# Will this change to a Trainium2 kernel pass its check?

The kernel runs 4 model parts in a row (aimv2, gmlpb, mamba370, rnnt) on the 8 cores of one Trainium2 chip. It is written with Tile and Bass and kept as a source tree under src/, which a build step joins into one file. The check builds it, runs it in the instruction-level simulator with the race detector on, and compares the outputs with a reference. The source before the change passes.

## The change

~~~diff
--- a/src/aimv2/gate_up.py
+++ b/src/aimv2/gate_up.py
@@ -10,7 +10,8 @@
     nc, pe, act, dve = k.nc, k.pe, k.act, k.dve
     h2T, hid = k["h2T"], k["hid"]
     banks = Ring([(k.bank[2 * i], k.bank[2 * i + 1]) for i in range(2)])
-    dve.hold(nc.tensor, ready)
+    for lane, c in ready:
+        lane.hold(nc.tensor, c)
     read, sg_read = {}, {}
     for g, (f0, cnt) in enumerate(HID_GROUPS):
         pair = banks.take(nc.tensor)
--- a/src/aimv2/project.py
+++ b/src/aimv2/project.py
@@ -1,5 +1,5 @@
 from src.common.dims import ABC, ACT, ALU, D
-from src.common.pe import flip, flip_out
+from src.common.pe import flip
 from src.common.norms import rstd
 from src.common.section import finished
 def project(k):
@@ -44,7 +44,8 @@
     for n in range(2):
         dve.hold(nc.tensor, scaled[n])
         view, c = flip(k, k.bank[6 + n], h0[:, 512 * n:512 * n + 512], ABC, 4)
-        last = flip_out(k, h2T[:, 4 * n:4 * n + 4, 0:ABC], view, c)
+        pe.hold(nc.scalar, c)
+        first = act(nc.scalar.copy(h2T[:, 4 * n:4 * n + 4, 0:ABC], view))
     act.hold(nc.vector, ready)
     c = dve(nc.vector.scalar_tensor_tensor(h1[:], x1[:], st[:, 5:6], k["gm_1"][:], ALU.mult, ALU.mult))
     dve.hold(nc.tensor, c)
@@ -53,5 +54,5 @@
     pe.hold(nc.vector, c)
     for n in range(2):
         last = nc.vector.tensor_copy(h2T[:, 4 * n:4 * n + 4, ABC:ABC + D], view[:, :, D * n:D * n + D])
-    return dve(last)
+    return [(act, first), (dve, dve(last))]
 
~~~

## Review

The change moves two PSUM evacuations in src/aimv2/project.py from flip_out to nc.scalar and returns a list of lane and count pairs. This read asks what project does before and after those lines, and which tiles it touches.

~~~text
$ cat -n src/aimv2/project.py | sed -n '1,60p'
1	from src.common.dims import ABC, ACT, ALU, D
2	from src.common.pe import flip, flip_out
3	from src.common.norms import rstd
4	from src.common.section import finished
5	def project(k):
6	    nc, pe, dve = k.nc, k.pe, k.dve
7	    x0, x1 = k["x1_0"], k["x1_1"]
8	    out = []
9	    for n in range(2):
10	        for h in range(8):
11	            k.stream.ready(nc.tensor, f"wo{h // 4}")
12	            last = nc.tensor.matmul(k.bank[n][0:ABC, :], k["recv1a"][:, h, :], k[f"wo{h // 4}"][:, h % 4, 512 * n:512 * n + 512], start=h == 0, stop=h == 7)
13	        pe.hold(nc.vector, pe(last))
14	        cols = slice(512 * n, 512 * n + 512)
15	        out.append(dve(nc.vector.tensor_tensor(x0[:, cols], k.bank[n][0:ABC, :], k["xo_0"][:, cols], ALU.add)))
16	    for h in range(8):
17	        for n in range(2):
18	            last = nc.tensor.matmul(k.bank[2][D * n:D * n + D, :], k["recv1b"][:, h, :], k[f"wo{h // 4}"][:, h % 4, 512 * n:512 * n + 512], start=h == 0, stop=h == 7)
19	    c = pe(last)
20	    for j in range(2):
21	        k.stream.release(f"wo{j}", pe, c)
22	    return out, c
23	def norm(k, added, c):
24	    nc, pe, act, dve, st = k.nc, k.pe, k.act, k.dve, k["stats2"]
25	    x0, x1, h0, h1 = k["x1_0"], k["x1_1"], k["h2_0"], k["h2_1"]
26	    for n in range(2):
27	        dve.hold(nc.scalar, added[n])
28	        cols = slice(512 * n, 512 * n + 512)
29	        act(nc.scalar.activation(h0[:, cols], x0[:, cols], ACT.Square, scale=1 / 32, accum_out=st[0:ABC, n:n + 1]))
30	    act.hold(nc.vector)
31	    total = dve(nc.vector.tensor_tensor(st[0:ABC, 2:3], st[0:ABC, 0:1], st[0:ABC, 1:2], ALU.add))
32	    ready = rstd(k, st[0:ABC, 3:4], st[0:ABC, 2:3], [(dve, total)])
33	    pe.hold(nc.vector, c)
34	    added1 = dve(nc.vector.tensor_tensor(x1[:], k.bank[2][:], k["xo_1"][:], ALU.add))
35	    act.hold(nc.vector, ready)
36	    scaled = [dve(nc.vector.scalar_tensor_tensor(h0[:, 512 * n:512 * n + 512], x0[:, 512 * n:512 * n + 512], st[0:ABC, 3:4], k["gm_0"][:, 512 * n:512 * n + 512],
37	                                                 ALU.mult, ALU.mult)) for n in range(2)]
38	    dve.hold(nc.scalar, added1)
39	    dve_fold = act(nc.scalar.activation(h1[:], x1[:], ACT.Square, scale=1 / 32, accum_out=st[:, 4:5]))
40	    act.hold(nc.tensor, dve_fold)
41	    c = pe(nc.tensor.matmul(k.bank[3][:, 0:1], k["fold"][:], st[:, 4:5], start=True, stop=True))
42	    ready = rstd(k, st[:, 5:6], k.bank[3][:, 0:1], [(pe, c)])
43	    h2T = k["h2T"]
44	    for n in range(2):
45	        dve.hold(nc.tensor, scaled[n])
46	        view, c = flip(k, k.bank[6 + n], h0[:, 512 * n:512 * n + 512], ABC, 4)
47	        last = flip_out(k, h2T[:, 4 * n:4 * n + 4, 0:ABC], view, c)
48	    act.hold(nc.vector, ready)
49	    c = dve(nc.vector.scalar_tensor_tensor(h1[:], x1[:], st[:, 5:6], k["gm_1"][:], ALU.mult, ALU.mult))
50	    dve.hold(nc.tensor, c)
51	    finished(k, ["xo_0", "xo_1", "gm_0", "gm_1"], (dve, c))
52	    view, c = flip(k, k.bank[0], h1[:], 128, 4)
53	    pe.hold(nc.vector, c)
54	    for n in range(2):
55	        last = nc.vector.tensor_copy(h2T[:, 4 * n:4 * n + 4, ABC:ABC + D], view[:, :, D * n:D * n + D])
56	    return dve(last)
~~~

The read showed norm flipping h0 through k.bank[6 + n] and evacuating with flip_out at lines 44 to 47, then h1 through k.bank[0] at line 52. This read asks which engine flip_out uses, what flip waits on, and how hold and the lane counter work.

~~~text
$ cat -n src/common/pe.py | sed -n '1,70p'
1	from src.common.dims import ALU, BF16
2	def mm(k, out, lhsT, rhs, start, stop=False):
3	    return k.nc.tensor.matmul(out, lhsT, rhs, start=start, stop=stop, skip_group_check=True)
4	def flip(k, bank, src, n, tiles, width=128):
5	    step = 1024 // tiles
6	    ps = bank[:].bitcast(BF16).rearrange("p (t n) -> p t n", n=step)
7	    for t in range(tiles):
8	        last = k.nc.tensor.transpose(ps[0:width, t, 0:n], src[:, width * t:width * t + width], k["ident"][0:n, 0:n])
9	    return ps[0:width, :, 0:n], k.pe(last)
10	def flip_out(k, out, view, count, cols=None):
11	    k.pe.hold(k.nc.vector, count)
12	    if cols is None:
13	        return k.dve(k.nc.vector.tensor_copy(out, view))
14	    tiles = view.shape[1]
15	    for t in range(tiles):
16	        c = k.dve(k.nc.vector.tensor_scalar(out[:, t, :], view[:, t, :], cols[:, t:t + 1], cols[:, tiles + t:tiles + t + 1], ALU.mult, ALU.add))
17	    return c
18	class Feed:
19	    def __init__(self, *pieces):
20	        self.queue = list(pieces)
21	    def add(self, *pieces):
22	        self.queue += pieces
23	    def take(self, n=1):
24	        for i in range(n):
25	            while self.queue:
26	                try:
27	                    next(self.queue[0])
28	                    break
29	                except StopIteration:
30	                    self.queue.pop(0)
31	            else:
32	                return i
33	        return n
34	    def drain(self):
35	        while self.take():
36	            pass
37	def warm(k, bank, n, columns=512):
38	    for _ in range(n):
39	        last = k.nc.tensor.matmul(bank[:, 0:columns], k["ones"][:], k["ones"][:, 0:1].to_broadcast([128, columns]), start=True, stop=True)
40	    return k.pe(last)
~~~

The same question needs the definition of the lane and of its hold, plus every place where norm and gate_up are called. This grep asks where those names are defined and used in src/.

~~~text
$ grep -rnE 'class |def hold|def norm|norm\(|gate_up|def __call__|flip_out' src
src/aimv2/norm.py:4:from src.common.pe import flip, flip_out
src/aimv2/norm.py:8:class Norm:
src/aimv2/norm.py:39:            self.drained[i] = (k.dve, flip_out(k, out, self.view, self.turned[i]))
src/aimv2/project.py:2:from src.common.pe import flip, flip_out
src/aimv2/project.py:23:def norm(k, added, c):
src/aimv2/project.py:47:        last = flip_out(k, h2T[:, 4 * n:4 * n + 4, 0:ABC], view, c)
src/aimv2/dense.py:2:from src.aimv2.gate_up import gate_up
src/aimv2/dense.py:22:        ready = norm(k, added, c)
src/aimv2/dense.py:36:        ready = gate_up(k, ready, behind)
src/aimv2/attention.py:9:from src.common.pe import Feed, flip_out, warm
src/aimv2/attention.py:37:                flip_out(k, k["ga"][:].unsqueeze(1), *view)
src/aimv2/scores.py:4:class Scores:
src/aimv2/attend.py:4:class Attend:
src/aimv2/attend.py:38:    def normalize(self, b):
src/aimv2/gate_up.py:9:def gate_up(k, ready, behind):
src/common/kit.py:4:class Banks:
src/common/kit.py:13:class Kit:
src/common/arena.py:12:class Arena:
src/common/stream.py:4:class Stream:
src/common/lanes.py:1:class Lane:
src/common/lanes.py:6:    def __call__(self, inst, by=1):
src/common/lanes.py:12:    def hold(self, engine, count=None):
src/common/lanes.py:17:class Ring:
src/common/vectors.py:4:from src.common.pe import flip, flip_out
src/common/vectors.py:42:    flip_out(k, k["cols"][:].unsqueeze(1), view, c)
src/common/vectors.py:44:    flip_out(k, k["ucols"][:].unsqueeze(1), view, c)
src/common/pe.py:10:def flip_out(k, out, view, count, cols=None):
src/common/pe.py:18:class Feed:
src/gmlpb/dense_in.py:2:from src.common.pe import flip, flip_out
src/gmlpb/dense_in.py:13:def norm_in(k, ready, banks):
src/gmlpb/dense_in.py:20:    return flip_out(k, k["ghT"][:], view, c, column(k, "gmlpb_g_a0", 8))
src/gmlpb/dense_in.py:35:def norm_second(k, done):
src/gmlpb/position.py:13:class Turn:
src/mamba370/mix.py:3:class Mix:
src/mamba370/project.py:13:class Project:
src/mamba370/own.py:2:from src.common.pe import flip, flip_out
src/mamba370/own.py:7:def norm_in(k, ready, bank):
src/mamba370/own.py:15:    return flip_out(k, k["send4"][:], view, c)
src/rnnt/drive.py:2:from src.common.pe import flip, flip_out, mm
src/rnnt/drive.py:8:    dve.hold(nc.tensor, flip_out(k, xT[:], view, c))
(44 lines in all)
~~~

flip_out waits on k.pe and copies on nc.vector with a k.dve tick, flip itself waits on nothing, and norm is called at src/aimv2/dense.py line 22. This read asks what a lane counts and what hold with a count does.

~~~text
$ cat -n src/common/lanes.py | sed -n '1,50p'
1	class Lane:
2	    def __init__(self, tc, name):
3	        self.sem, self.n, self.seen = tc.alloc_semaphore(name), 0, {}
4	    def restart(self):
5	        self.n, self.seen = 0, {}
6	    def __call__(self, inst, by=1):
7	        inst.then_inc(self.sem, by)
8	        self.n += by
9	        return self.n
10	    def dma(self, inst):
11	        return self(inst, 16)
12	    def hold(self, engine, count=None):
13	        count = self.n if count is None else count
14	        if count > self.seen.get(engine.engine, 0):
15	            engine.wait_ge(self.sem, count)
16	            self.seen[engine.engine] = count
17	class Ring:
18	    def __init__(self, items):
19	        self.items, self.turn = list(items), -1
20	        self.credit = [None] * len(self.items)
21	    def take(self, *engines):
22	        self.turn += 1
23	        credit = self.credit[self.turn % len(self.items)]
24	        for lane, count in credit or ():
25	            for engine in engines:
26	                lane.hold(engine, count)
27	        return self.items[self.turn % len(self.items)]
28	    def give(self, *credit):
29	        self.credit[self.turn % len(self.items)] = credit
~~~

norm in src/aimv2/project.py is called only with its result named ready at line 22 of dense.py, and ready goes to gate_up at line 36. This read asks what dense.py does with ready between the two.

~~~text
$ cat -n src/aimv2/dense.py | sed -n '1,80p'
1	from src.aimv2.down import first_out, first_sums
2	from src.aimv2.gate_up import gate_up
3	from src.aimv2.project import norm, project
4	from src.common import vectors
5	from src.common.dims import ACT, GELU, LN_EXP, SILU
6	from src.common.pe import warm
7	from src.common.section import finished, section
8	from src.gmlpb import dense_in
9	from src.gmlpb.loads import constants
10	from src.gmlpb.position import Turn
11	from src.mamba370 import weights
12	ISSUE = {1: "down01", 2: "win1", 3: "win0", 5: "wout1"}
13	def dense(k):
14	    nc = k.nc
15	    with section(k, "aimv2_dense"):
16	        added, c = project(k)
17	        k.pe.hold(nc.sync, c)
18	        rows = constants(k, k.io[0])
19	        k.stream.issue("wpg")
20	        turn = Turn(k)
21	        turn.tiles(k.bank[4:6])
22	        ready = norm(k, added, c)
23	        k.stream.take(nc.vector)
24	        nc.scalar.preload_act_table_set(SILU)
25	        for _ in range(2):
26	            copied = turn.copy(nc.scalar, k.act)
27	        def behind(g):
28	            if g == 0:
29	                vectors.turn(k, k.bank[6:8])
30	            if g in ISSUE:
31	                k.stream.issue(ISSUE[g])
32	            if g == 1:
33	                weights.halves(k)
34	            if 2 <= g <= 4:
35	                weights.fold(k, g - 2)
36	        ready = gate_up(k, ready, behind)
37	        nc.scalar.preload_act_table_set(LN_EXP)
38	        k.act(nc.scalar.activation(k["hf"][:], k["hdt"][:, 1, :], ACT.Exp))
39	        copied[0].hold(nc.tensor, copied[1])
40	        k.dve.hold(nc.tensor, ready)
41	        first_sums(k, 0, k.bank[4])
42	        ready = first_out(k, 0, k.bank[4])
43	        turn.tiles([k.bank[b] for b in (5, 7, 3, 6)])
44	        warm(k, k.bank[0], 4)
45	        ready = dense_in.norm_in(k, ready, [k.bank[4]])
46	        nc.scalar.preload_act_table_set(GELU)
47	        for engine, lane in ((nc.scalar, k.act), (nc.scalar, k.act), (nc.vector, k.dve), (nc.vector, k.dve)):
48	            copied = turn.copy(engine, lane)
49	        k.io[0].hold(nc.tensor, rows)
50	        k.io[0].hold(nc.vector, rows)
51	        done = dense_in.second_half(k, ready, k.bank[0:3])
52	        nc.scalar.preload_act_table_set(LN_EXP)
53	        c = dense_in.norm_second(k, done)
54	        ready = dense_in.rstd_second(k, c)
55	        send = dense_in.scale_second(k, ready)
56	        finished(k, "gvn", (k.dve, send))
57	        nc.scalar.preload_act_table_set(GELU)
58	        banks = [k.bank[b] for b in (3, 6, 7, 5)]
59	        copied[0].hold(nc.tensor, copied[1])
60	        k.act.hold(nc.tensor, done[0])
61	        counts = dense_in.first_half(k, banks)
62	        k.act.hold(nc.tensor, done[2])
63	        turn.tiles(k.bank[0:2])
64	        dense_in.gelu_first(k, counts, banks)
65	        for _ in range(2):
66	            turned = turn.copy(nc.vector, k.dve)
67	        last = warm(k, k.bank[4], 14)
68	        finished(k, ["wposT", "bank0", "bank1"], turned, (k.pe, last))
69	        finished(k, "bank2", (k.act, done[2]), (k.pe, last))
~~~

gate_up is defined at line 9 of src/aimv2/gate_up.py and takes ready. This read asks which banks it writes first, which tiles it reads, and which waits stand before those accesses.

~~~text
$ cat -n src/aimv2/gate_up.py | sed -n '1,60p'
1	from src.aimv2.config import HID_GROUPS
2	from src.common.dims import ACT, ALU, OWN
3	from src.common.lanes import Ring
4	def _weight(k, which, f):
5	    if f < 20:
6	        name = f"{('gate', 'up')[which]}{f // 4}"
7	        return name, k[name][:, :, 128 * (f % 4):128 * (f % 4) + 128]
8	    return "gu5", k["gu5"][:, which, :, 128 * (f - 20):128 * (f - 20) + 128]
9	def gate_up(k, ready, behind):
10	    nc, pe, act, dve = k.nc, k.pe, k.act, k.dve
11	    h2T, hid = k["h2T"], k["hid"]
12	    banks = Ring([(k.bank[2 * i], k.bank[2 * i + 1]) for i in range(2)])
13	    dve.hold(nc.tensor, ready)
14	    read, sg_read = {}, {}
15	    for g, (f0, cnt) in enumerate(HID_GROUPS):
16	        pair = banks.take(nc.tensor)
17	        for which in range(2):
18	            for i in range(cnt):
19	                name, w = _weight(k, which, f0 + i)
20	                k.stream.ready(nc.tensor, name)
21	                for kt in range(8):
22	                    last = nc.tensor.matmul(pair[which][:, OWN * i:OWN * i + OWN], w[:, kt, :], h2T[:, kt, :], start=kt == 0, stop=kt == 7)
23	            c = pe(last)
24	            for i in range(cnt):
25	                f = f0 + i
26	                if f % 4 == 3 and f < 20 or f == 21:
27	                    name, _ = _weight(k, which, f)
28	                    if name != "gu5" or which:
29	                        k.stream.release(name, pe, c)
30	            read[which] = c
31	        sg = k[f"sg{g % 2}"]
32	        view = [p[:, 0:OWN * cnt].rearrange("p (i t) -> p i t", t=OWN) for p in pair]
33	        pe.hold(nc.scalar, read[0])
34	        if g >= 2:
35	            dve.hold(nc.scalar, sg_read[g - 2])
36	        c = act(nc.scalar.activation(sg[:, 0:cnt], view[0], ACT.Silu))
37	        act.hold(nc.vector, c)
38	        pe.hold(nc.vector, read[1])
39	        sg_read[g] = dve(nc.vector.tensor_tensor(hid[:, f0:f0 + cnt], sg[:, 0:cnt], view[1], ALU.mult))
40	        banks.give((act, c), (dve, sg_read[g]))
41	        behind(g)
42	    return dve.n
~~~

gate_up now holds nc.tensor on both lanes before reading h2T; dense.py line 29 rewrites bank 6 and 7 later. Hazards to close: bank 6 and 7 reuse; lost pe waits on nc.vector; scalar queue order. norm also calls rstd and finished, both still unread. This read asks which engine rstd runs on and which lane its result counts.

~~~text
$ cat -n src/common/norms.py | sed -n '1,50p'
1	from src.common.dims import ACT
2	def rstd(k, out, var, ready=()):
3	    nc, act = k.nc, k.act
4	    for lane, count in ready:
5	        lane.hold(nc.scalar, count)
6	    act(nc.scalar.activation(out, var, ACT.Ln, bias=k["eps"][0:out.shape[0], :]))
7	    act.hold(nc.scalar)
8	    return act(nc.scalar.activation(out, out, ACT.Exp, scale=-0.5))
9	def row_stats(k, st, x, n, parts, ready=()):
10	    nc, dve = k.nc, k.dve
11	    for lane, count in ready:
12	        lane.hold(nc.vector, count)
13	    for i in range(parts):
14	        dve(nc.vector.bn_stats(st[0:n, 8 + 6 * i:14 + 6 * i], x[0:n, 512 * i:512 * i + 512]))
15	    dve.hold(nc.vector)
16	    c = dve(nc.vector.bn_aggr(st[0:n, 0:2], st[0:n, 8:8 + 6 * parts]))
17	    return rstd(k, st[0:n, 2:3], st[0:n, 1:2], [(dve, c)])
~~~

dense.py lines 20 to 26 put turn.tiles and turn.copy around norm, the copies on nc.scalar with k.act. This read asks which waits and banks Turn uses, and whether its copies lean on a count that the change moves.

~~~text
$ cat -n src/gmlpb/position.py | sed -n '1,60p'
1	from src.common.dims import A, AB, ABC, BF16
2	def permute(k, tiles):
3	    g = k.nc.gpsimd
4	    for t in tiles:
5	        name = f"wp{t // 4}"
6	        k.stream.ready(g, name)
7	        src, out = k[name][:, t % 4, :], k[f"wpp{t}"]
8	        g.tensor_copy(out[:, :, 0:A].rearrange("p c (i j) -> p c i j", i=10), src[:, 0:480].rearrange("p (i c j) -> p c i j", i=10, c=8))
9	        g.tensor_copy(out[:, :, A:AB], src[:, 480:512].rearrange("p (c r) -> p c r", c=8))
10	        c = k.pool(g.tensor_copy(out[:, :, AB:ABC], src[:, 512:768].rearrange("p (c r) -> p c r", c=8)))
11	        if t % 4 == 3:
12	            k.stream.release(name, k.pool, c)
13	class Turn:
14	    def __init__(self, k):
15	        self.k, self.done, self.open = k, 0, []
16	    def tiles(self, banks):
17	        k = self.k
18	        for bank in banks:
19	            ps, t = bank[:].bitcast(BF16)[0:ABC, 0:768].rearrange("p (c t) -> p c t", c=8), self.done
20	            for c in range(8):
21	                last = k.nc.tensor.transpose(ps[:, c], k[f"wpp{t}"][:, c, :], k["ident"][0:ABC, 0:ABC])
22	            self.open.append((t, ps, k.pe(last)))
23	            self.done += 1
24	    def copy(self, engine, lane):
25	        k = self.k
26	        t, ps, count = self.open.pop(0)
27	        k.pe.hold(engine, count)
28	        copy = engine.copy if engine is k.nc.scalar else engine.tensor_copy
29	        return lane, lane(copy(k["wposT"][:, :, ABC * t:ABC * t + ABC], ps))
~~~

On the printed lines gate_up waits for both lanes, and rstd and Turn count k.act on nc.scalar in emitted order. dense.py line 29 calls vectors.turn on k.bank[6:8] after group 0 of gate_up. This read asks which waits stand before its writes to banks 6 and 7, which norm now reads on nc.scalar.

~~~text
$ cat -n src/common/vectors.py | sed -n '1,60p'
1	import concourse.bass as bass
2	from src.common.arena import CONST
3	from src.common.dims import BF16, F32
4	from src.common.pe import flip, flip_out
5	FIRST = {"gmlpb_g_a0": 0, "gmlpb_b_a0": 4, "mamba370_g_a": 8, "mamba370_g_o": 16, "taps": 32, "rnnt_g_m": 48, "rnnt_b_m": 52, "rnnt_b_mup": 56}
6	ROWS = 72
7	PLAN = {
8	    "rows": (CONST + 3488, [ROWS, 128], BF16),
9	    "cols": (CONST + 3744, [128, ROWS], F32),
10	    "urows": (CONST + 4032, [16, 96], BF16),
11	    "ucols": (CONST + 4224, [96, 16], F32),
12	    "skip": (CONST + 4288, [128, 2], BF16),
13	    "hdt": (CONST + 4320, [128, 2, 4], BF16),
14	    "hf": (CONST + 4352, [128, 4], F32),
15	    "h0": (CONST + 4384, [128, 128], BF16),
16	    "ghalf": (CONST + 4640, [128, 4], F32),
17	}
18	def column(k, name, n):
19	    return k["cols"][:, FIRST[name]:FIRST[name] + n]
20	def load(k, lane):
21	    nc, ins, rows = k.nc, k.ins, k["rows"]
22	    start, pid = nc.gpsimd.dma_start, nc.gpsimd.partition_id()
23	    for name, lo in FIRST.items():
24	        if name != "taps":
25	            src = ins[name].rearrange("(k p) -> k p", p=128)
26	            lane.dma(start(out=rows[lo:lo + src.shape[0], :], in_=src))
27	    taps, lo = ins["mamba370_taps"], FIRST["taps"]
28	    for f in range(2):
29	        lane.dma(start(out=rows[lo + 4 * f:lo + 4 * f + 4, :], in_=taps[:, bass.ds(pid * 256 + 128 * f, 128)]))
30	        lane.dma(start(out=rows[lo + 8 + 4 * f:lo + 12 + 4 * f, :], in_=taps[:, 2048 + 128 * f:2176 + 128 * f]))
31	    lane.dma(start(out=k["urows"][:], in_=ins["gmlpb_b_in0"][0:1536].rearrange("(u p) -> u p", p=96)))
32	    for h in range(4):
33	        out = k["skip"][64 * (h % 2):64 * (h % 2) + 64, h // 2:h // 2 + 1]
34	        lane.dma(start(out=out, in_=ins["mamba370_skip"][h:h + 1].partition_broadcast(64), allow_slow_non_contiguous=True))
35	    for i, n in enumerate(("dt_bias", "a_log")):
36	        lane.dma(start(out=k["hdt"][:, i, :], in_=ins[f"mamba370_{n}"].partition_broadcast(128)))
37	    for g in range(4):
38	        lane.dma(start(out=k["h0"][32 * g:32 * g + 6, :], in_=ins["rnnt_h0"][:, 128 * g:128 * g + 128]))
39	    return lane.n
40	def turn(k, banks):
41	    view, c = flip(k, banks[0], k["rows"], ROWS, 1)
42	    flip_out(k, k["cols"][:].unsqueeze(1), view, c)
43	    view, c = flip(k, banks[1], k["urows"], 16, 1, 96)
44	    flip_out(k, k["ucols"][:].unsqueeze(1), view, c)
~~~

Also open: nc.scalar and nc.vector now write interleaved column ranges of h2T with no order between them. The two writers: columns 0 to ABC on nc.scalar, ABC to ABC + D on nc.vector. This read asks for the values of ABC, D and OWN.

~~~text
$ cat -n src/common/dims.py | sed -n '1,30p'
1	from concourse import mybir
2	BF16, F32 = mybir.dt.bfloat16, mybir.dt.float32
3	ACT, ALU, AX = mybir.ActivationFunctionType, mybir.AluOpType, mybir.AxisListType
4	CORES = 8
5	LN_EXP, SILU, GELU, SIGMOID = "natural_log_exp_and_others", "silu_and_others", "gelu_apprx_tanh_and_others", "sigmoid_and_others"
6	STEPS, SEQ = 10, 6
7	A, B, C, D = 60, 4, 32, 64
8	AB, ABC, OWN = A + B, A + B + C, A + B + C + D
9	def rows_a(t, width):
10	    return t[0:480, 0:width].rearrange("(i c j) f -> c i j f", i=STEPS, c=CORES, j=SEQ)
~~~

OWN is 160. Does the changed kernel pass?

## Verdict

1. The change moves two h2T copies from nc.vector to nc.scalar and returns both lanes from norm.
2. Read before write of h2T: the old single dve count covered all copies. Now gate_up holds nc.tensor on (act, first), the second scalar copy's count, and on (dve, last), before its matmuls. Closed.
3. Banks 6 and 7: vectors.turn (dense.py line 29) transposes into them after gate_up's act hold in the same PE order. Bank 0's reader stays under the dve hold; the bank 3 read of rstd precedes first on nc.scalar. Closed.
4. Interleaved h2T writers: nc.scalar has columns 0 to 96, nc.vector 96 to 160, disjoint elements. The detector's SBUF granularity was not read; likely by element, as wposT is also written so by two engines.
5. Lost pe waits on nc.vector: line 49 writes h1 after the act hold on ready, which also orders x1; line 53 then holds a later pe count. Closed.
6. Queue order: the scalar copies wait for flips that wait for scaled; nothing there waits for a later scalar instruction. No cycle found.
7. The weightiest risk is step 4; it comes out likely harmless.

Forecast: passes.

## The check

~~~text
tile_stack_aimv2_gmlpb_mamba370_rnnt.py: 50 modules, 1967 lines
Relative error of output 0 in the simulator: 3.386e-03
Relative error of output 1 in the simulator: 5.365e-03
Relative error of output 2 in the simulator: 7.181e-03
Relative error of output 3 in the simulator: 8.456e-03
1 passed
~~~

## What the pass rests on

The check passed, with relative errors from 3.386e-03 to 8.456e-03, so it reported no conflict between the two writers of h2T. The act count handed to gate_up is the new order between the scalar copies and the matmuls. Does the detector report h2T or banks 6 and 7 without it?

The pair (act, first) makes nc.tensor wait in gate_up for the scalar copies into h2T columns 0 to 96. Without it, nc.tensor holds only the dve count handed to gate_up. That count follows the bank 0 flip and the h1 write, which waits on act only up to ready, a count taken before these copies. The gate_up matmuls of groups 0 and 1 then read h2T with nothing ordering them behind these copies (from group 2 on, banks.take holds nc.tensor on a later act count), and vectors.turn rewrites banks 6 and 7 equally unordered. The kernel should fail in the race detector, even if the copies land in time.

~~~diff
--- a/src/aimv2/project.py
+++ b/src/aimv2/project.py
@@ -54,5 +54,5 @@
     pe.hold(nc.vector, c)
     for n in range(2):
         last = nc.vector.tensor_copy(h2T[:, 4 * n:4 * n + 4, ABC:ABC + D], view[:, :, D * n:D * n + D])
-    return [(act, first), (dve, dve(last))]
+    return [(dve, dve(last))]
 
~~~

Data race: the detector likely raises RaceCondition on h2T between a scalar copy at the flip loop of norm in project.py and a gate_up matmul at gate_up.py's h2T read.

~~~text
tile_stack_aimv2_gmlpb_mamba370_rnnt.py: 50 modules, 1967 lines
E   concourse.bass_interp.WorkerRaceCondition: Worker process crashed during simulation: 1 (exit code 1), 2 (exit code 1), 3 (exit code 1), 4 (exit code 1), 5 (exit code 1), 6 (exit code 1), 7 (exit code 1), 8 (exit code 1)
E   Worker 1 raised bass_rust.RaceCondition: Single-core race (core 0)
E   READ(timed_kernel/h2T_1331) without proper synchronization with prior op WRITE(timed_kernel/h2T_1331) which is Activation instruction #85, but this READ is only synchronized with Activation instructions through #84.
E   Prior Instruction I-1338 : ACT TensorCopy wait:S[pe]>=103 out=[dt.bfloat16@timed_kernel/h2T_1331_set:[[1280, 128], [160, 4], [1, 96]]] in=[dt.bfloat16@bank6_set:[[1024, 128], [256, 4], [1, 96]]]  update:S[act]++1 layer=timed_kernel
E   Current Instruction I-1363 :  PE Matmult wait:S[slot4]>=16 out=[dt.float32@bank0_set:[[512, 128], [1, 160]]] in=[dt.bfloat16@timed_kernel/h2T_1331_set:[[1280, 128], [1, 160]], dt.bfloat16@timed_kernel/gate0_154_set:[[4096, 128], [1, 128]]] start_tensor_calc=True stop_tensor_calc=False tile_size=(128, 128) tile_position=(0, 0)  layer=timed_kernel
E   Prior WRITE AP: PhysicalAccessPattern(ap=[[1280, 128], [160, 4], [1, 96]], offset=0, dtype=dt.bfloat16, dynamic_ap_info=None, memref='timed_kernel/h2T_1331', memsetref='timed_kernel/h2T_1331_set', shape_register=None, bass_ap=None)
E   Current READ AP: PhysicalAccessPattern(ap=[[1280, 128], [1, 160]], offset=0, dtype=dt.bfloat16, dynamic_ap_info=None, memref='timed_kernel/h2T_1331', memsetref='timed_kernel/h2T_1331_set', shape_register=None, bass_ap=None)
E   Shadow view of prior WRITE:686
E   Shadow view of current READ:696
E   Prior Instruction Traceback:
E     File "test_sim_stack_aimv2_gmlpb_mamba370_rnnt.py", line 1161, in test_tile_stack_aimv2_gmlpb_mamba370_rnnt
E       _rtest()
E     File "test_sim_stack_aimv2_gmlpb_mamba370_rnnt.py", line 867, in test_tile_stack_aimv2_gmlpb_mamba370_rnnt
E       _ret = tile_stack_aimv2_gmlpb_mamba370_rnnt_kernel(tc, ins, outs)
E     File "src/main.py:26, in tile_stack_aimv2_gmlpb_mamba370_rnnt_kernel
E       schedule__run(k)
E     File "src/schedule.py:29, in schedule__run
E       aimv2_dense__dense(k)
E     File "src/aimv2/dense.py:22, in aimv2_dense__dense
E       ready = aimv2_project__norm(k, added, c)
E     File "src/aimv2/project.py:48, in aimv2_project__norm
E       first = act(nc.scalar.copy(h2T[:, 4 * n:4 * n + 4, 0:common_dims__ABC], view))
E   Current Instruction Traceback:
E     File "test_sim_stack_aimv2_gmlpb_mamba370_rnnt.py", line 1161, in test_tile_stack_aimv2_gmlpb_mamba370_rnnt
E       _rtest()
E     File "test_sim_stack_aimv2_gmlpb_mamba370_rnnt.py", line 867, in test_tile_stack_aimv2_gmlpb_mamba370_rnnt
E       _ret = tile_stack_aimv2_gmlpb_mamba370_rnnt_kernel(tc, ins, outs)
E     File "src/main.py:26, in tile_stack_aimv2_gmlpb_mamba370_rnnt_kernel
E       schedule__run(k)
E     File "src/schedule.py:29, in schedule__run
E       aimv2_dense__dense(k)
E     File "src/aimv2/dense.py:36, in aimv2_dense__dense
E       ready = aimv2_gate_up__gate_up(k, ready, behind)
E     File "src/aimv2/gate_up.py:23, in aimv2_gate_up__gate_up
E       last = nc.tensor.matmul(pair[which][:, common_dims__OWN * i:common_dims__OWN * i + common_dims__OWN], w[:, kt, :], h2T[:, kt, :], start=kt == 0, stop=kt == 7)
E   caused by RuntimeError: in instruction I-1363: OpDebugInfo(OpDebugInfoData { op_name: None, tensorizer_id: None, filename: Some("tile_stack_aimv2_gmlpb_mamba370_rnnt.py"), lineno: Some(895), bass_funcname: Some("aimv2_gate_up__gate_up"), kernel_name: Some("test_tile_stack_aimv2_gmlpb_mamba370_rnnt:timed_kernel"), 
E   (The other workers' errors are in this exception's `raised`, and on stderr.)
1 failed
~~~

## Why

In src/aimv2/project.py, norm now fills h2T columns 0 to 96 with nc.scalar copies from banks 6 and 7, while nc.vector fills the remaining columns from bank 0. The changed norm returns an act count and a dve count, and gate_up in src/aimv2/gate_up.py holds nc.tensor on both before its matmuls read h2T. That version passed. With (act, first) taken out of the list, worker 1 raised RaceCondition: the matmul's read of h2T was synchronized with Activation instructions through #84, while the bank 6 copy was #85. The runs do not isolate the later reuse of banks 6 and 7 by vectors.turn, nor the dve count. In these runs, the h2T read held where nc.tensor waited for the last copy of each engine writing h2T, and failed where one such engine's count was left out.

Read before the verdict: src/aimv2/project.py:1-60, src/common/pe.py:1-70, src/common/lanes.py:1-50, src/aimv2/dense.py:1-80, src/aimv2/gate_up.py:1-60, src/common/norms.py:1-50, src/gmlpb/position.py:1-60, src/common/vectors.py:1-60, src/common/dims.py:1-30.
